# Will this change to a Trainium2 kernel pass its check?

The kernel runs 3 model parts in a row (unet, mamba780, pythia1b) on the 8 cores of one Trainium2 chip. It is written with Tile and Bass and kept as a source tree under src/, which a build step joins into one file. The check builds it, runs it in the instruction-level simulator with the race detector on, and compares the outputs with a reference. The source before the change passes.

## The change

~~~diff
--- a/src/common/exchange.py
+++ b/src/common/exchange.py
@@ -49,4 +49,21 @@
             k.pool.wait_ge(k.sem("p2p"), calls * len(engines(r)))
         else:
             k.pool.nop()
+DBG = [("un.q1", 1), ("un.k1", 1), ("un.q2", 1), ("un.k2", 1), ("un.nm", 2), ("un.res", 2), ("un.ln", 2)]
+def probe(k, name):
+    for arm in k.pool.switch_core_id(n=128):
+        r = arm.logical % CORES
+        if r == 0:
+            k.pool.nop()
+            continue
+        peer = get_cc_xor_peer_info(arm.logical, r)
+        mask = 1 << engines(r)[0]
+        k.pool.remote_sem_update(k.sem(DBG[r - 1][0]), k.sem("mn.sqa"), peer.peer_pid, peer.peer_routing_id, mask)
+def probe_wait(k, name):
+    for arm in k.pool.switch_core_id(n=128):
+        if arm.logical % CORES == 0:
+            for r in range(1, CORES):
+                k.pool.wait_ge(k.sem(DBG[r - 1][0]), DBG[r - 1][1] + (1 if name == "D" else 2))
+        else:
+            k.pool.nop()
 
--- a/src/pythia/output.py
+++ b/src/pythia/output.py
@@ -1,4 +1,4 @@
-from src.common.exchange import deal, to_all
+from src.common.exchange import deal, probe, probe_wait, to_all
 from src.common.kernel import ALU, AXIS
 from src.common.stream import RING, TURN, ring
 from src.common.turn import columns, turn
@@ -30,8 +30,11 @@
     s, v, p, dv = k.sb, k.dve, k.pool, k.sem("po.dv")
     v.wait_ge(k.sem("po.pe"), 1)
     v.tensor_copy(s["po"][:].rearrange("p c t -> p (c t)"), bank[:, 0 : TOK * CHUNKS]).then_inc(dv, 1)
+    p.wait_ge(ring(k, L_DN1), TURN * (L_DN1 // RING + 1))
+    probe(k, "D")
     p.wait_ge(dv, 3)
     deal(k, s["rv"][:], s["po"][:].rearrange("p c t -> p (c t)"), "R p (S f) -> S p R f", k.sem("po.r"), k.sem("mg.l"))
+    probe_wait(k, "D")
 def reduce_dve(k):
     s, v, dv = k.sb, k.dve, k.sem("po.dv")
     v.wait_ge(k.sem("po.r"), 16)
~~~

## Review

The diff adds probe and probe_wait in src/common/exchange.py and calls them around deal in src/pythia/output.py. What do the existing functions of src/common/exchange.py do with semaphores?

~~~text
$ cat -n src/common/exchange.py | sed -n '1,60p'
1	from concourse.replica_groups import get_cc_xor_peer_info
2	from src.common.kernel import CORES
3	PIECES = 64
4	def to_all(k, dst, src, pattern, arrived, local, **sizes):
5	    return k.pool.remote_dma_broadcast_einops(dst, src, remote_sem=arrived, local_sem=local, repeat=pattern, sizes=sizes or None)
6	def deal(k, dst, src, pattern, arrived, local):
7	    return k.pool.remote_dma_broadcast_einops(dst, src, remote_sem=arrived, local_sem=local, rearrange=pattern)
8	def arrival(k, n, piece):
9	    return k.sem(f"ag{n % 2}{piece}")
10	def gather160(k, n, buf, wide, fold, cut, sem, value):
11	    width = wide.shape[1]
12	    js = width // 128
13	    local = k.sem("agl")
14	    def straight(piece, a, b):
15	        to_all(k, buf[:, 0:8, a:b], wide[:, a:b], "R p t -> S p R t", arrival(k, n, piece), local)
16	    k.pool.wait_ge(sem, value - 1)
17	    straight("A", 0, cut)
18	    k.pool.wait_ge(sem, value)
19	    for h in range(2):
20	        to_all(k, buf[:, 8 + h, 0:width], fold[h : 32 * js : 2, :], "R (j c) t -> S (R c) (j t)", arrival(k, n, "F"), local, j=js)
21	    straight("B", cut, width)
22	def engines(rank):
23	    mask = get_cc_xor_peer_info(rank, rank).peer_dma_mask
24	    return [e for e in range(16) if mask >> e & 1]
25	GAIN = sum(len(engines(r)) for r in range(1, CORES))
26	def to_rank0(k, moves, sem):
27	    for arm in k.pool.switch_core_id(n=128):
28	        r = arm.logical % CORES
29	        if r == 0:
30	            k.pool.nop()
31	            continue
32	        peer = get_cc_xor_peer_info(arm.logical, r)
33	        assert peer.peer_dma_mask == sum(1 << e for e in engines(r))
34	        todo = moves(r)
35	        for i, (dst, src) in enumerate(todo):
36	            mask = sum(1 << e for e in engines(r)[i :: len(todo)])
37	            k.pool.remote_dma(dst, src, k.sem(sem), k.sem("p2p"), peer.peer_pid, peer.peer_routing_id, mask)
38	def on_rank0_wait(k, sem, value, ready):
39	    for arm in k.pool.switch_core_id(n=128):
40	        if arm.logical % CORES == 0:
41	            k.pool.wait_ge(k.sem(sem), value)
42	        else:
43	            k.pool.nop()
44	    k.pool.nop().then_inc(k.sem(ready), 1)
45	def sends_done(k, calls):
46	    for arm in k.pool.switch_core_id(n=128):
47	        r = arm.logical % CORES
48	        if r:
49	            k.pool.wait_ge(k.sem("p2p"), calls * len(engines(r)))
50	        else:
51	            k.pool.nop()
~~~

The diff places a ring wait on L_DN1 and probe ahead of the dv wait in src/pythia/output.py. What do the functions of that file do on each engine, before and after the changed lines?

~~~text
$ cat -n src/pythia/output.py | sed -n '1,80p'
1	from src.common.exchange import deal, to_all
2	from src.common.kernel import ALU, AXIS
3	from src.common.stream import RING, TURN, ring
4	from src.common.turn import columns, turn
5	from src.pythia.config import B_DOWN, B_O, CHUNKS, HEAD, TOK, UP
6	from src.pythia.plan import L_DN0, L_DN1, L_PO
7	def begin(k):
8	    k.dve.tensor_scalar(k.sb["eye8"][:], k.sb["eye"][:], 0.125, None, ALU.mult).then_inc(k.sem("po.dv"), 1)
9	    b = k.sb["pcol"]
10	    k.dve.tensor_tensor(b[:, B_O : B_O + 2], b[:, B_O : B_O + 2], b[:, B_DOWN : B_DOWN + 2], ALU.add).then_inc(k.sem("po.dv"), 1)
11	def partial(k, bank):
12	    s, pe = k.sb, k.pe
13	    pe.wait_ge(k.sem("po.dv"), 1)
14	    pe.wait_ge(k.sem("pn.ac"), 1)
15	    pe.matmul(bank[:, 0 : TOK * CHUNKS], s["eye8"][:], s["xT"][:].rearrange("p c t -> p (c t)"), start=True, stop=False, skip_group_check=True)
16	    pe.wait_ge(ring(k, L_PO), TURN * (L_PO // RING + 1))
17	    pe.wait_ge(k.sem("pa.dv"), 11)
18	    for o in range(CHUNKS):
19	        for m in range(2):
20	            pe.matmul(bank[:, TOK * o : TOK * o + TOK], s["pwo"][:, m, 128 * o : 128 * o + 128], s["mixT"][:, m], start=False, stop=False, skip_group_check=True)
21	    for load in (L_DN0, L_DN1):
22	        pe.wait_ge(ring(k, load), TURN * (load // RING + 1))
23	    pe.wait_ge(k.sem("pf.ac"), 1)
24	    for o in range(CHUNKS):
25	        for j in range(UP):
26	            mm = pe.matmul(bank[:, TOK * o : TOK * o + TOK], s["wdown"][:, j, 128 * o : 128 * o + 128], s["hid"][:, j], start=False,
27	                           stop=(j == UP - 1), skip_group_check=True)
28	    mm.then_inc(k.sem("po.pe"), 1)
29	def send(k, bank):
30	    s, v, p, dv = k.sb, k.dve, k.pool, k.sem("po.dv")
31	    v.wait_ge(k.sem("po.pe"), 1)
32	    v.tensor_copy(s["po"][:].rearrange("p c t -> p (c t)"), bank[:, 0 : TOK * CHUNKS]).then_inc(dv, 1)
33	    p.wait_ge(dv, 3)
34	    deal(k, s["rv"][:], s["po"][:].rearrange("p c t -> p (c t)"), "R p (S f) -> S p R f", k.sem("po.r"), k.sem("mg.l"))
35	def reduce_dve(k):
36	    s, v, dv = k.sb, k.dve, k.sem("po.dv")
37	    v.wait_ge(k.sem("po.r"), 16)
38	    v.tensor_reduce(s["ysl"][:].rearrange("p m t -> p (m t)"), s["rv"][:].rearrange("p r f -> p f r"), AXIS.X, ALU.add).then_inc(dv, 1)
39	    v.wait_ge(dv, 4)
40	    bias = s["pcol"][:, B_O : B_O + 2].unsqueeze(2).to_broadcast([128, 2, TOK])
41	    v.tensor_tensor(s["ysl"][:], s["ysl"][:], bias, ALU.add).then_inc(dv, 1)
42	def rows(k, bank):
43	    s, pe, v, p, dv = k.sb, k.pe, k.dve, k.pool, k.sem("po.dv")
44	    pe.wait_ge(dv, 5)
45	    turn(k, [(dst, s["ysl"][:, m]) for m, dst in enumerate(columns(bank[0:TOK], 2))]).then_inc(k.sem("po.pe"), 1)
46	    v.wait_ge(k.sem("po.pe"), 2)
47	    v.tensor_copy(s["y2s"][:], bank[0:TOK, 0:HEAD]).then_inc(dv, 1)
48	    p.wait_ge(dv, 6)
49	    to_all(k, s["y2row"][:], s["y2s"][:], "R p c -> S p (R c)", k.sem("po.y"), k.sem("mg.l"))
~~~

The diff borrows the semaphores un.q1, un.k1, un.q2, un.k2, un.nm, un.res, un.ln and mn.sqa. Where in src are these names incremented or waited on?

~~~text
$ grep -rnE 'un\.(q1|k1|q2|k2|nm|res|ln)|mn\.sqa|"un\.|f"un' src
src/mamba/proj.py:11:    k.pe.wait_ge(k.sem("un.y"), 4)
src/mamba/norm.py:6:SPLIT = (("mn.sqd", range(0, 6)), ("mn.sqa", range(6, 10)))
src/mamba/norm.py:15:        k.act.activation(sq[:, ch], y[:, ch], ACT.Square).then_inc(k.sem("mn.sqa"), 1)
src/mamba/rows.py:9:    p.wait_ge(k.sem("un.y"), 4)
src/schedule.py:52:    k.pe.wait_ge(k.sem("un.h"), 8)
src/schedule.py:185:    on_rank0_wait(k, "un.rows", GAIN, "y0.ok")
src/unet/config.py:10:SHARD |= {f"unet_w_{x}": (None, PAIRS) for x in "qkv"} | {f"unet_b_{x}": (PAIRS,) for x in "qkv"}
src/unet/config.py:11:SHARD |= {"unet_w_o": (None, EIGHT)} | {f"unet_{x}": (EIGHT,) for x in VECTORS if x != "time"} | {"unet_time": (None, EIGHT)}
src/unet/output.py:7:    v, s, o, y, g, w, vec = k.dve, k.sb, k.sem("un.o"), k.sem("un.y"), k.sb["gB"], k.sb["wo"], k.sb["vec"]
src/unet/output.py:17:    pe, v, s, o, y = k.pe, k.dve, k.sb, k.sem("un.o"), k.sem("un.y")
src/unet/output.py:27:    k.sp.wait_ge(k.sem("un.y"), 4)
src/unet/output.py:28:    k.sp.dma_start(out=rows_view(dram)[:, :, 0:MINE], in_=k.sb["xt"][:]).then_inc(k.sem("un.own"), 16)
src/unet/output.py:30:    k.pool.wait_ge(k.sem("un.y"), 4)
src/unet/output.py:31:    to_rank0(k, lambda r: [(rows_view(dram)[:, :, MINE * r : MINE * r + MINE], k.sb["xt"][:])], "un.rows")
src/unet/plan.py:63:    return [_rows(k.sb[f"wc{c}"][:, :, j], k.ins[f"unet_w_c{c}"][j]) for j in js]
src/unet/plan.py:65:    dst, src, odd = k.sb[f"w{x}"], k.ins[f"unet_w_{x}"], k.rank(k.sp) % 2
src/unet/conv.py:9:    pe, cv = k.pe, k.sem("un.cv")
src/unet/conv.py:34:    s, a, h = k.sb, k.act, k.sem("un.h")
src/unet/conv.py:42:    gather160(k, n, k.sb[buf], k.sb["h0"][:], k.sb["h1"], CUT, k.sem("un.h"), 2 * n + 2)
src/unet/conv.py:60:    vec, v, cv = k.sb["vec"], k.dve, k.sem("un.cv")
src/unet/conv.py:72:    s, vec, v, cv, dv = k.sb, k.sb["vec"], k.dve, k.sem("un.cv"), k.sem("un.res")
src/unet/conv.py:73:    v.wait_ge(k.sem("un.h"), 2)
src/unet/attention.py:12:        pe.wait_ge(k.sem("un.qa"), 1)
src/unet/attention.py:13:        pe.wait_ge(k.sem("un.qd"), 1)
src/unet/attention.py:15:        pe.wait_ge(k.sem("un.qa"), 2)
src/unet/attention.py:16:        pe.wait_ge(k.sem("un.qd"), 2)
src/unet/attention.py:18:        pe.wait_ge(k.sem("un.mx"), 2 * t - 2)
src/unet/attention.py:20:        pe.wait_ge(k.sem("un.ex"), 1)
src/unet/attention.py:22:    pe.matmul(hi[:], q[64:128, at : at + 128], key[64:128, :]).then_inc(k.sem("un.sc"), 1)
src/unet/attention.py:25:    v.wait_ge(k.sem("un.sc"), t + 1)
src/unet/attention.py:28:        v.tensor_reduce(k.sb["negm"][:, head, col : col + 1], k.ps[bank][:], AXIS.X, ALU.max, negate=True).then_inc(k.sem("un.mx"), 1)
src/unet/attention.py:35:    k.pe.wait_ge(k.sem("un.mx"), value)
src/unet/attention.py:38:    mm.then_inc(k.sem("un.st"), 1)
src/unet/attention.py:44:    pe, a, s, ex = k.pe, k.act, k.sb, k.sem("un.ex")
src/unet/attention.py:47:        pe.wait_ge(k.sem("un.qa"), 2)
src/unet/attention.py:48:        pe.wait_ge(k.sem("un.qd"), 2)
src/unet/attention.py:50:        pe.wait_ge(k.sem("un.qd"), 3)
src/unet/attention.py:56:    mm.then_inc(k.sem("un.st"), 1)
src/unet/attention.py:58:        a.wait_ge(k.sem("un.st"), 5)
src/unet/attention.py:60:    a.wait_ge(k.sem("un.st"), 2 + rt if rt < 3 else 6)
(70 lines in all)
~~~

That list was cut at 40 of 70 lines; send is the deal path, with pool waiting for po.dv 3, and engines(r) returns mask bits. un.res is used in src/unet/conv.py and mn.sqa in src/mamba/norm.py. Which lines name the seven borrowed semaphores or mn.sqa?

~~~text
$ grep -rnE 'un\.(q1|k1|q2|k2|nm|res|ln)"|un\.\{|mn\.sqa|f"un' src
src/mamba/norm.py:6:SPLIT = (("mn.sqd", range(0, 6)), ("mn.sqa", range(6, 10)))
src/mamba/norm.py:15:        k.act.activation(sq[:, ch], y[:, ch], ACT.Square).then_inc(k.sem("mn.sqa"), 1)
src/unet/config.py:10:SHARD |= {f"unet_w_{x}": (None, PAIRS) for x in "qkv"} | {f"unet_b_{x}": (PAIRS,) for x in "qkv"}
src/unet/config.py:11:SHARD |= {"unet_w_o": (None, EIGHT)} | {f"unet_{x}": (EIGHT,) for x in VECTORS if x != "time"} | {"unet_time": (None, EIGHT)}
src/unet/plan.py:63:    return [_rows(k.sb[f"wc{c}"][:, :, j], k.ins[f"unet_w_c{c}"][j]) for j in js]
src/unet/plan.py:65:    dst, src, odd = k.sb[f"w{x}"], k.ins[f"unet_w_{x}"], k.rank(k.sp) % 2
src/unet/conv.py:72:    s, vec, v, cv, dv = k.sb, k.sb["vec"], k.dve, k.sem("un.cv"), k.sem("un.res")
src/unet/attention.py:98:    ln = k.sem("un.ln")
src/unet/attention.py:102:    a.activation(s[rec][:], s[rec][:], ACT.Exp, scale=-1.0).then_inc(k.sem("un.nm"), 1)
src/unet/attention.py:103:    v.wait_ge(k.sem("un.nm"), 1 + i)
src/unet/load.py:18:        k.act.dma_start(out=s["vrow"][i : i + 1, :], in_=ins[f"unet_{name}"].unsqueeze(0)).then_inc(k.sem("in.v1"), 16)
src/unet/load.py:26:        row = ins[f"unet_{name}"]
src/unet/load.py:31:        row = ins[f"unet_b_{x}"].unsqueeze(0)
src/unet/qkv.py:12:        for bank, name, done in ((0, "wq", "un.q1"), (1, "wk", "un.k1"))])
src/unet/qkv.py:20:    mm.then_inc(k.sem("un.q2"), 1)
src/unet/qkv.py:27:    mm.then_inc(k.sem("un.k2"), 1)
src/unet/qkv.py:37:    a.wait_ge(k.sem("un.q1"), 1)
src/unet/qkv.py:40:    a.wait_ge(k.sem("un.k2"), 1)
src/unet/qkv.py:42:    v.wait_ge(k.sem("un.k1"), 1)
src/unet/qkv.py:44:    v.wait_ge(k.sem("un.q2"), 1)
~~~

Line 185 of src/schedule.py was printed alone. What stands in the last part of the file, including the end of the kernel?

~~~text
$ cat -n src/schedule.py | sed -n '161,230p'
161	    rows.partial_pe(k, 8, b[5], rows.copied(k, 1))
162	    p_norm.affine(k, 0, "ha")
163	    p_norm.affine(k, 1, "hm")
164	    p_output.begin(k)
165	    k.pe.wait_ge(*rows.copied(k, 2))
166	    for i, out in enumerate((b[4][:, 0:48], b[4][:, 48:96], b[6][:, 0:48])):
167	        p_qkv.project(k, i, out)
168	    rows.copy(k, 7, b[7])
169	    rows.copy(k, 8, b[5])
170	    rows.partial_send(k, 2)
171	    k.pe.wait_ge(*rows.copied(k, 3))
172	    p_qkv.finish(k, b[4][:, 0:96], b[6][:, 0:48], b[0])
173	    k.pe.wait_ge(*rows.copied(k, 5))
174	    p_attention.scores(k, b[3], b[1])
175	    p_attention.softmax(k, b[1])
176	    ffn.up(k, b[0], range(0, 4))
177	    k.pe.wait_ge(k.sem("pq.dv"), 3)
178	    p_attention.turn(k, b[3], b[4])
179	    p_attention.mix(k, b[6])
180	    ffn.up(k, b[0], range(4, 8))
181	    load_table(k, GELU)
182	    ffn.gelu(k, b[0])
183	    p_output.partial(k, b[1])
184	    p_output.send(k, b[1])
185	    on_rank0_wait(k, "un.rows", GAIN, "y0.ok")
186	def last_rows(k, y1):
187	    b = k.ps
188	    rows.finish(k, 0, b[2], rows.copied(k, 8))
189	    rows.send(k, y1[0], 0)
190	    rows.finish(k, 1, b[5])
191	    rows.send(k, y1[1], 1)
192	    rows.finish(k, 2, b[7])
193	    p_output.reduce_dve(k)
194	    rows.send(k, y1[2], 2)
195	    p_output.rows(k, b[0])
196	    for j in range(3):
197	        k.pool.wait_ge(k.sem(f"mo.own{j}"), 48)
198	        on_rank0_wait(k, f"mo.rows{j}", GAIN, f"y1.{j}")
199	    k.pool.wait_ge(k.sem("po.y"), 16)
200	    k.pool.wait_ge(k.sem("agl"), PIECES * 5)
201	    k.pool.wait_ge(k.sem("mg.l"), 16 * 6)
202	    k.pool.wait_ge(k.sem("mr.l"), 16 * 3)
203	    sends_done(k, 4)
204	def store(k, out, dram):
205	    with k.tc.If(k.rank(k.sp) == 0):
206	        k.nc.sync.dma_start(out=out, in_=dram[:, :])
207	def run(k):
208	    arena.place(k, unet.PLAN)
209	    arena.place(k, mamba.PLAN)
210	    arena.place(k, pythia.PLAN)
211	    arena.banks(k)
212	    y0 = k.nc.dram_tensor("y0_rows", [512, 1280], BF)
213	    y1 = [k.nc.dram_tensor(f"y1_rows{j}", [128, 1536], BF) for j in range(3)]
214	    with arena.section(k, "unet"):
215	        unet_layer(k)
216	    with arena.section(k, "mamba", [("y0.ok", [y0]), *((f"y1.{j}", [y1[j]]) for j in range(3))]):
217	        mamba_stream(k, y0)
218	        mamba_layer(k, y0)
219	        pythia_layer(k)
220	        last_rows(k, y1)
221	        k.sp.wait_ge(*stream.loaded(k, pythia.L_DN1))
222	    with k.tc.manual_schedule(engines={mybir.EngineType.SP}):
223	        store(k, k.outs[0], y0)
224	        for j, i in enumerate(rows.BLOCKS):
225	            store(k, k.outs[1][128 * i : 128 * i + 128], y1[j])
226	        k.nc.sync.dma_start(out=k.outs[2], in_=k.sb["y2row"][:])
~~~

The grep gave un.ln at line 98 and un.nm at lines 102 and 103 of src/unet/attention.py. How many increments does each of the two get, and who waits?

~~~text
$ cat -n src/unet/attention.py | sed -n '86,145p'
86	        mm.then_inc(k.sem("un.st"), 1)
87	def mix_shared(k):
88	    k.pe.wait_ge(k.sem("un.ex"), 14)
89	    for rt in range(4):
90	        for bank, val in ((6, k.sb["v0"][:, rt, 128:160]), (7, k.sb["ones_bf"][:, 0:32])):
91	            for j in range(4):
92	                mm = k.pe.matmul(k.ps[bank][32 * j : 32 * j + 32, 0:128], val, k.sb["ptc"][:, rt, 128 * j : 128 * j + 128],
93	                                 start=(rt == 0), stop=(rt == 3), tile_position=(0, 32 * j))
94	    mm.then_inc(k.sem("un.st"), 1)
95	def normalize(k, i):
96	    a, v, s = k.act, k.dve, k.sb
97	    rec, mixed, sums, h = (("rec0", k.ps[0][:], k.ps[1][:], "h0"), ("rec1", k.ps[6][:, 0:128], k.ps[7][:, 0:128], "h1"))[i]
98	    ln = k.sem("un.ln")
99	    a.wait_ge(k.sem("un.st"), 9 + i)
100	    a.activation(s[rec][:], sums, ACT.Ln).then_inc(ln, 1)
101	    a.wait_ge(ln, 1 + i)
102	    a.activation(s[rec][:], s[rec][:], ACT.Exp, scale=-1.0).then_inc(k.sem("un.nm"), 1)
103	    v.wait_ge(k.sem("un.nm"), 1 + i)
104	    if i == 0:
105	        v.wait_ge(k.sem("agl"), PIECES * 3)
106	    v.tensor_tensor(s[h][:], mixed, s[rec][:], ALU.mult).then_inc(k.sem("un.h"), 1)
107	def run(k, act_gap):
108	    load_table(k, EXP_LN)
109	    qkv.query_key(k)
110	    qkv.shared_query(k)
111	    qkv.evacuate(k, act_gap)
112	    score(k, 0)
113	    score(k, 1)
114	    qkv.shared_key(k)
115	    score(k, 2)
116	    qkv.value(k, (0, 1))
117	    score(k, 3)
118	    qkv.value(k, (2, 3))
119	    for t in range(4):
120	        maximum(k, t)
121	    qkv.evacuate_value(k)
122	    score(k, 4)
123	    minus_max(k, k.ps[0], ((0, 0, range(4)), (64, 1, range(4))), 8)
124	    k.act.wait_ge(k.sem("un.st"), 1)
125	    k.act.copy(k.sb["mrow"][:], k.ps[0][:]).then_inc(k.sem("un.ex"), 1)
126	    own(k, 0)
127	    own(k, 1)
128	    score(k, 5)
129	    maximum(k, 4)
130	    maximum(k, 5)
131	    own(k, 2)
132	    minus_max(k, k.ps[6], ((0, 2, (0, 1)), (64, 2, (2, 3))), 12)
133	    own(k, 3)
134	    mix_own(k, 0)
135	    mix_own(k, 1)
136	    shared(k, 0)
137	    mix_own(k, 2)
138	    shared(k, 1)
139	    mix_own(k, 3)
140	    normalize(k, 0)
141	    mix_shared(k)
142	    normalize(k, 1)
~~~

Lines 98 to 103 of attention.py give un.ln and un.nm two increments each. mn.sqa is incremented at line 15 of src/mamba/norm.py and named at line 6. Which engine waits on it, at what value?

~~~text
$ cat -n src/mamba/norm.py | sed -n '1,50p'
1	from src.common.exchange import arrival
2	from src.common.kernel import ACT, ALU
3	from src.common.roots import by_pool
4	from src.mamba.config import CH, CHUNKS, EPS
5	GATHER = 4
6	SPLIT = (("mn.sqd", range(0, 6)), ("mn.sqa", range(6, 10)))
7	def squares(k):
8	    y, sq = k.sb["yT"], k.sb["sq"]
9	    for eng in (k.dve, k.act):
10	        for piece, value in (("A", 48), ("F", 96), ("B", 48)):
11	            eng.wait_ge(arrival(k, GATHER, piece), value)
12	    for ch in SPLIT[0][1]:
13	        k.dve.tensor_tensor(sq[:, ch], y[:, ch], y[:, ch], ALU.mult).then_inc(k.sem("mn.sqd"), 1)
14	    for ch in SPLIT[1][1]:
15	        k.act.activation(sq[:, ch], y[:, ch], ACT.Square).then_inc(k.sem("mn.sqa"), 1)
16	def sums(k, bank):
17	    s, pe, v, tp, dv = k.sb, k.pe, k.dve, k.sem("mn.pe"), k.sem("mn.dv")
18	    for name, chunks in SPLIT:
19	        pe.wait_ge(k.sem(name), len(chunks))
20	    for i in range(3):
21	        for ch in range(CHUNKS):
22	            mm = pe.matmul(bank[:, i : i + 1], s["sq"][:, ch, 128 * i : 128 * i + 128], s["wcol"][:, ch : ch + 1], start=(ch == 0), stop=(ch == 9))
23	    mm.then_inc(tp, 1)
24	    v.wait_ge(tp, 1)
25	    v.tensor_scalar(s["rst"][:], bank[:, 0:3], 1.0 / CH, EPS, ALU.mult, ALU.add).then_inc(dv, 1)
26	    k.pool.wait_ge(dv, 1)
27	    by_pool(k, s["rst"][:]).then_inc(k.sem("mn.pool"), 1)
28	def spread(k, bank):
29	    s, pe, tp = k.sb, k.pe, k.sem("mn.pe")
30	    pe.wait_ge(k.sem("mn.pool"), 1)
31	    for i in range(3):
32	        mm = pe.matmul(bank[:, 128 * i : 128 * i + 128], s["rst"][:, i : i + 1].to_broadcast([128, 128]), s["eye"][:])
33	    mm.then_inc(tp, 1)
34	    k.dve.wait_ge(tp, 2)
35	    k.dve.tensor_copy(s["Rb"][:], bank[:, 0:384]).then_inc(k.sem("mn.dv"), 1)
~~~

mn.sqa gets four increments from ACT and PE waits for four in sums. The names L_DN0, L_DN1 and L_PO are imported from src/pythia/plan.py in output.py. What load numbers do they have?

~~~text
$ grep -rnE 'L_[A-Z0-9]+.*=|L_DN1' src
src/mamba/plan.py:33:L_U, L_UX, L_BC, L_BCX, L_Z, L_ZX, L_KP, L_O = range(FIRST, FIRST + 8)
src/pythia/output.py:6:from src.pythia.plan import L_DN0, L_DN1, L_PO
src/pythia/output.py:21:    for load in (L_DN0, L_DN1):
src/pythia/plan.py:20:L_VP, L_UP0, L_UP1, L_DN0, L_PO, L_DN1 = range(MAMBA_LOADS, MAMBA_LOADS + 6)
src/schedule.py:221:        k.sp.wait_ge(*stream.loaded(k, pythia.L_DN1))
src/unet/plan.py:57:L_C1, L_C2, L_Q, L_K, L_QS, L_KS = 0, 2, 5, 6, 7, 8
~~~

L_DN1 is the last load of src/pythia/plan.py, so its ring value is a final one. The probe's local semaphore mn.sqa has no wait after the probe in the files read. Which library lines speak of sends or semaphores at a program's end?

~~~text
$ grep -rnE '(can|may|must|could) (not )?end |end of (the )?(program|kernel)|program'"'"'?s? end|in flight (at|when)|still in flight' lib/concourse
(library or docs, not printed)
~~~

The grep named lib/concourse/bass_interp.py line 5480, where the simulator raises if a program ends with certain increments. Which increments does the check reach?

~~~text
$ cat -n lib/concourse/bass_interp.py | sed -n '5465,5540p'
(library or docs, not printed)
~~~

The end check raises for a DMA increment that no engine of the core waited for, if there is a race detector and check_outstanding_dma is set. In lib/concourse, what sets that flag?

~~~text
$ grep -rnE 'check_outstanding_dma|def check_program_end|[Oo]utstanding (DMA|remote)|no engine (of|on) (this|the) core' lib/concourse
(library or docs, not printed)
~~~

check_outstanding_dma defaults to True at lines 5054 of bass_interp.py and 199 of timeline_sim.py; what the detector excuses was not shown. The weightiest finding is mn.sqa: the listing of norm.py shows its raise at line 15 and its wait through SPLIT (lines 6, 18, 19), both ahead of the probe, while the simulator checks at the end for unwaited increments. Does the changed kernel pass?

## Verdict

1. The change makes ranks 1 to 7 send rank 0 one data-less update each, with mn.sqa as local semaphore; rank 0 waits for seven semaphores after deal.
2. Counts: q2 and k2 get one local increment each (qkv.py 20, 27), un.ln and un.nm two (attention.py 100, 102). One engine in the mask likely adds one, so their waits at 2 and 3 can be met. Rank 0's earlier waits precede its gather of gB (attention.py 103, 106), which the peers' later work likely follows.
3. Deadlock: L_DN1 is the last load (plan.py 20). PE already waits for it (output.py 21, 22) before po.pe, po.dv and Pool's wait for 3. Pool's new wait adds no cycle; each deal still precedes probe_wait.
4. The old rv traffic keeps its wait for po.dv 3.
5. PE's wait for mn.sqa 4 precedes Pool's mn.dv wait (norm.py 19, 26), so the new increment comes after it.
6. The largest risk: before, local completions were waited for at schedule.py 200 to 203. No later wait covers mn.sqa on ranks 1 to 7. bass_interp.py 5479 to 5492 raises, with a race detector and the flag set, for a DMA increment that no engine of the core waited for; the flag defaults to True (5054). Whether a data-less update's local increment counts is open, but likely.

Forecast: semaphore race.

## The check

~~~text
tile_stack_unet_mamba780_pythia1b.py: 39 modules, 1878 lines
E   concourse.bass_interp.WorkerRaceCondition: Worker process crashed during simulation: 2 (exit code 1), 3 (exit code 1), 5 (exit code 1), 6 (exit code 1), 7 (exit code 1), 8 (exit code 1)
E   Worker 2 raised bass_rust.SemaphoreRace: Pool (I-7157) clears semaphore 167:mn_sqa from 5 to 0 but is not ordered after these increments of it, which may then land after it:
E     Pool (I-3325) (incremented it to 5)
E   (The other workers' errors are in this exception's `raised`, and on stderr.)
1 failed
~~~

## Finding the cause

Pool clears mn_sqa from 5 to 0 without order after the increment to 5, by Pool I-3325. Which exact lines of src/common/exchange.py send the update and wait, as the file now stands?

~~~text
$ cat -n src/common/exchange.py | sed -n '45,70p'
45	def sends_done(k, calls):
46	    for arm in k.pool.switch_core_id(n=128):
47	        r = arm.logical % CORES
48	        if r:
49	            k.pool.wait_ge(k.sem("p2p"), calls * len(engines(r)))
50	        else:
51	            k.pool.nop()
52	DBG = [("un.q1", 1), ("un.k1", 1), ("un.q2", 1), ("un.k2", 1), ("un.nm", 2), ("un.res", 2), ("un.ln", 2)]
53	def probe(k, name):
54	    for arm in k.pool.switch_core_id(n=128):
55	        r = arm.logical % CORES
56	        if r == 0:
57	            k.pool.nop()
58	            continue
59	        peer = get_cc_xor_peer_info(arm.logical, r)
60	        mask = 1 << engines(r)[0]
61	        k.pool.remote_sem_update(k.sem(DBG[r - 1][0]), k.sem("mn.sqa"), peer.peer_pid, peer.peer_routing_id, mask)
62	def probe_wait(k, name):
63	    for arm in k.pool.switch_core_id(n=128):
64	        if arm.logical % CORES == 0:
65	            for r in range(1, CORES):
66	                k.pool.wait_ge(k.sem(DBG[r - 1][0]), DBG[r - 1][1] + (1 if name == "D" else 2))
67	        else:
68	            k.pool.nop()
~~~

The six listed workers exclude 1 and 4, and the output printed the text for worker 2. Which other semaphores do the messages in check.log name?

~~~text
$ grep -rnE 'SemaphoreRace|RaceCondition|clears semaphore|incremented it|Error' check.log
29:bass_rust.SemaphoreRace: Pool (I-7157) clears semaphore 167:mn_sqa from 5 to 0 but is not ordered after these increments of it, which may then land after it:
44:bass_rust.SemaphoreRace: Pool (I-7157) clears semaphore 167:mn_sqa from 5 to 0 but is not ordered after these increments of it, which may then land after it:
59:bass_rust.SemaphoreRace: Pool (I-7157) clears semaphore 167:mn_sqa from 5 to 0 but is not ordered after these increments of it, which may then land after it:
74:bass_rust.SemaphoreRace: Pool (I-7157) clears semaphore 167:mn_sqa from 5 to 0 but is not ordered after these increments of it, which may then land after it:
89:bass_rust.SemaphoreRace: Pool (I-7157) clears semaphore 167:mn_sqa from 5 to 0 but is not ordered after these increments of it, which may then land after it:
104:bass_rust.SemaphoreRace: Pool (I-7157) clears semaphore 167:mn_sqa from 5 to 0 but is not ordered after these increments of it, which may then land after it:
119:E   concourse.bass_interp.WorkerRaceCondition: Worker process crashed during simulation: 2 (exit code 1), 3 (exit code 1), 5 (exit code 1), 6 (exit code 1), 7 (exit code 1), 8 (exit code 1)
120:E   Worker 2 raised bass_rust.SemaphoreRace: Pool (I-7157) clears semaphore 167:mn_sqa from 5 to 0 but is not ordered after these increments of it, which may then land after it:
121:E     Pool (I-3325) (incremented it to 5)
~~~

The printed lines of check.log name one semaphore, mn_sqa, in all their messages; the increment to 5, by Pool I-3325, is printed for worker 2 (line 121). Line 61 of exchange.py gives mn.sqa as local semaphore, and line 68 is a nop where a sender could wait. Does a wait for 5 in that arm order the clear after the increment?

The message names mn_sqa: Pool clears it from 5 to 0 and is not ordered after the increment to 5. ACT raises it four times (norm.py line 15) and PE waits for 4 (line 19). The fifth increment is the local completion of remote_sem_update at exchange.py line 61, which the change added for ranks 1 to 7. The arm of those ranks in probe_wait (line 68) is a nop, and no line of src/ waits for mn.sqa at 5, so the sender learns nothing of that completion before the clear. The final waits of last_rows cover agl, mg.l, mr.l and p2p. A wait for 5 on Pool after deal, in the senders' arm, needs all five increments and stands before the clear.

~~~diff
--- a/src/common/exchange.py
+++ b/src/common/exchange.py
@@ -65,5 +65,5 @@
             for r in range(1, CORES):
                 k.pool.wait_ge(k.sem(DBG[r - 1][0]), DBG[r - 1][1] + (1 if name == "D" else 2))
         else:
-            k.pool.nop()
+            k.pool.wait_ge(k.sem("mn.sqa"), 4 + (1 if name == "D" else 2))
 
~~~

The kernel likely passes: on ranks 1 to 7 Pool waits for mn.sqa at 5 after deal and so clears it after the local completion. Rank 0 keeps its seven waits. No new wait depends on a later Pool instruction, so a deadlock is unlikely.

~~~text
tile_stack_unet_mamba780_pythia1b.py: 39 modules, 1878 lines
Relative error of output 0 in the simulator: 2.766e-03
Relative error of output 1 in the simulator: 4.697e-03
Relative error of output 2 in the simulator: 5.477e-03
1 passed
~~~

## Why

In src/common/exchange.py, probe sends one remote_sem_update from each of ranks 1 to 7 with mn.sqa as its local semaphore. ACT raises mn.sqa four times and PE waits for 4 (src/mamba/norm.py); the local completion makes it 5. With a nop in those ranks' arm of probe_wait, the check reported a SemaphoreRace: Pool clears mn_sqa from 5 to 0, not ordered after the increment to 5. The patch replaced only that nop with a Pool wait for mn.sqa at 5, and the check passed with the probe in place. In these runs a local completion left unwaited before Pool's clear failed, and a Pool wait for it held, as do the waits of last_rows for agl, mg.l, mr.l and, on ranks 1 to 7, p2p.

Read before the verdict: src/common/exchange.py:1-60, src/pythia/output.py:1-80, src/schedule.py:161-230, src/unet/attention.py:86-145, src/mamba/norm.py:1-50, lib/concourse/bass_interp.py:5465-5540.
